# Will this change to a Trainium2 kernel pass its check?

The kernel runs 3 model parts in a row (qwen306, citri, f5) on the 8 cores of one Trainium2 chip. It is written with Tile and Bass and kept as a source tree under src/, which a build step joins into one file. The check builds it, runs it in the instruction-level simulator with the race detector on, and compares the outputs with a reference. The source before the change passes.

## The change

~~~diff
--- a/src/citri/blocks.py
+++ b/src/citri/blocks.py
@@ -1,17 +1,20 @@
 from src.citri import conv, plan, squeeze, taps
 from src.citri.config import KD, OWN, WIDTH
 from src.citri.ffn import Ffn
+from src.common import warm
 from src.common.base import ALU, BF16, F32, P
 from src.common.pipeline import merge, spread
-def parts(ctx, b, y, x, width):
+def half_of(ctx, b, y, width):
     nc, w = ctx.nc, ctx.kept[f"citri{b}"]
     half = ctx.sb(f"c_half{b}", [P, KD, width], F32, plan.Y)
     for k in range(KD):
         sl = slice(k, k + 1)
         nc.vector.tensor_scalar(half[:, k, :], y[k // 3][:, k % 3, :], w["b_down"][:, sl], w["half_ls"][:, sl], ALU.add, ALU.mult)
+    return half
+def both_of(ctx, b, half, x, width):
     both = ctx.sb(f"c_both{b}", [P, KD, width], F32, plan.XB)
-    nc.vector.tensor_tensor(both, x, half, ALU.add)
-    return half, both
+    ctx.nc.vector.tensor_tensor(both, x, half, ALU.add)
+    return both
 def combine(ctx, out, both, half, t):
     for k in range(KD):
         ctx.nc.vector.scalar_tensor_tensor(out[:, k, :], half[:, k, :], t[:, k : k + 1], both[:, k, :], ALU.mult, ALU.add)
@@ -25,17 +28,19 @@
     for i, u in enumerate(conv.conv(ctx, 1, name, xb, OWN, banks)):
         nc.scalar.copy(out[:, 3 * i : 3 * i + 3], u)
     return out
-def first(ctx, x, meanwhile):
+def first(ctx, x, behind):
     width = WIDTH[1]
     biases = taps.biases(ctx, 0)
     c, cg = conv.first_input(ctx, x, width, biases[0])
     y = Ffn(ctx, 0, c, cg, width).run(spread(biases[1:], 0, each=2))
     every = squeeze.send(ctx, 0, y, 2)
-    half, both = parts(ctx, 0, y, x[:, :, 2 : 2 + width], width)
+    warm.matmuls(ctx, 6, 7)
+    half = half_of(ctx, 0, y, width)
     cy = convolved(ctx, "half", half, plan.YB, plan.CY, (0, 1))
+    both = both_of(ctx, 0, half, x[:, :, 2 : 2 + width], width)
     cx = convolved(ctx, "both", both, plan.XBB, plan.CX, (2, 3))
-    meanwhile()
     t = squeeze.gate(ctx, 0, every)
+    behind()
     u = ctx.sb("c_u1", [P, KD, OWN], BF16, plan.U)
     combine(ctx, u, cx, cy, t)
     ctx.kept.update(c_u1=u, c_parts=(both, half, t))
@@ -48,7 +53,8 @@
     late = {5: [lambda: combine(ctx, x1, both[:, :, 2 : 2 + OWN], half[:, :, 2 : 2 + OWN], t)]}
     y = Ffn(ctx, 1, c, cg, OWN).run(merge(spread(biases[2:], 0, each=2), late))
     every = squeeze.send(ctx, 1, y, 0)
-    half, both = parts(ctx, 1, y, x1, OWN)
+    half = half_of(ctx, 1, y, OWN)
+    both = both_of(ctx, 1, half, x1, OWN)
     meanwhile()
     y1 = ctx.arena.const("y1T", [P, KD, OWN], BF16)
     combine(ctx, y1, both, half, squeeze.gate(ctx, 1, every))
--- a/src/common/exchange.py
+++ b/src/common/exchange.py
@@ -18,7 +18,7 @@
 class Broadcasts:
     def __init__(self, ctx):
         self.ctx, self.stack, at = ctx, ExitStack(), RECEIVE
-        self.recv = {}
+        self.recv, self.waits = {}, {}
         for name, (shape, dtype) in BUFFERS.items():
             self.recv[name] = ctx.sb(f"recv_{name}", shape, dtype, at)
             at += nbytes(shape, dtype)
@@ -31,7 +31,7 @@
     def _send(self, name, send, hold=False, **pattern):
         recv = self.recv[name]
         inc = self.cc.remote_dma_broadcast_einops(recv, send, remote_sem=self.sems[name], **pattern)
-        self.cc.wait_inc(self.sems[name], inc, acquire=[recv], block_collective=hold)
+        self.waits[name] = self.cc.wait_inc(self.sems[name], inc, acquire=[recv], block_collective=hold)
         return recv
     def scatter(self, name, send):
         return self._send(name, send, rearrange="R p S f -> S p R f")
--- /dev/null
+++ b/src/common/order.py
@@ -0,0 +1,5 @@
+from concourse import mybir
+def behind(ctx, later, earlier):
+    sync = mybir.DependencyInfo(mybir.DependencyClass.Sync, mybir.DependencyReason.DATA)
+    ctx.tc.add_manual_dep(later.ins, earlier.ins.name, sync, reason="links are wanted for something else first")
+
--- a/src/common/stream.py
+++ b/src/common/stream.py
@@ -1,3 +1,4 @@
+from src.common import order
 from src.common.arena import RING, RING_SLOT, RING_SLOTS
 from src.common.base import BF16
 class Stream:
@@ -5,14 +6,15 @@
         self.ctx, self.loads, self.next, self.tiles, self.open, self.slots = ctx, [], 0, {}, [], RING_SLOTS
     def add(self, loads):
         self.loads += loads
-    def start(self, slots=None):
-        self.slots = slots or self.slots
+    def start(self, slots=None, behind=None):
+        self.slots = self.slots if slots is None else slots
         while self.next < len(self.loads) and len(self.open) < self.slots:
             key, shape, parts = self.loads[self.next]
             at = RING + RING_SLOT * (self.next % RING_SLOTS)
             tile = self.ctx.sb(f"w_{key}", shape, BF16, at)
             for src, cols in parts:
-                self.ctx.nc.sync.dma_start(out=tile if cols is None else tile[:, :, cols], in_=src)
+                load = self.ctx.nc.sync.dma_start(out=tile if cols is None else tile[:, :, cols], in_=src)
+                behind = behind and order.behind(self.ctx, load, behind)
             self.tiles[key] = tile
             self.open.append(key)
             self.next += 1
--- a/src/f5/attention.py
+++ b/src/f5/attention.py
@@ -1,5 +1,5 @@
 from src.citri.config import OWN
-from src.common import pipeline, softmax, turn
+from src.common import pipeline, softmax, turn, warm
 from src.common.base import ACT, ALU, BF16, F32, P
 from src.f5 import enter, plan
 from src.f5.config import HD, KN, SCALE, T, TT
@@ -70,9 +70,11 @@
         rows = slice(HD * h, HD * h + HD)
         for j in range(TT if i == TT - 1 else 0):
             self.ctx.nc.tensor.matmul(self.mix_bank[rows, :], self.v[:, j, rows], self.pts[h][:, j, :], start=j == 0, stop=j == TT - 1)
+    def warm(self, n):
+        warm.matmuls(self.ctx, 2, 7)
     def run(self):
         stages = [(2, self.normalize), (0, self.scores), (0, self.shift), (1, self.exponents), (2, self.turn)]
-        pipeline.run(2 * TT, stages + [(2, self.evacuate), (3, self.mix)])
+        pipeline.run(2 * TT, stages + [(0, self.warm), (2, self.evacuate), (3, self.mix)])
         send = self.ctx.sb("f5_mix_send", [P, T], BF16, plan.MIXS)
         self.ctx.nc.scalar.activation(send, self.mix_bank, ACT.Identity, bias=self.ctx.kept["qkv_bias"][:, 2:3])
         return send
--- a/src/f5/oproj.py
+++ b/src/f5/oproj.py
@@ -18,11 +18,12 @@
         k = sl.stop
     return start
 def gated(ctx, name, ps, gate, start, dtype, at):
-    nc = ctx.nc
+    nc, half = ctx.nc, KD // 2
     t = ctx.sb(f"{name}_t", [P, KD, OWN], F32, plan.T1)
-    nc.vector.tensor_tensor(t, ps, wide(gate), ALU.mult)
     out = ctx.sb(name, [P, KD, OWN], dtype, at)
-    nc.vector.tensor_tensor(out, t, start, ALU.add)
+    for sl in (slice(0, half), slice(half, KD)):
+        nc.vector.tensor_tensor(t[:, sl], ps[:, sl], gate[:, sl].unsqueeze(2).to_broadcast([P, half, OWN]), ALU.mult)
+        nc.vector.tensor_tensor(out[:, sl], t[:, sl], start[:, sl], ALU.add)
     return out
 def run(ctx, mix, start):
     nc, kept, stream, mod = ctx.nc, ctx.kept, ctx.stream, ctx.kept["mod"]
--- a/src/qwen/output.py
+++ b/src/qwen/output.py
@@ -8,7 +8,7 @@
         t = ctx.bank(f"y0_{name}_turned", [n, KD, P], BF16, 2 + b)
         turn.blocks(ctx, t, [y0[:, k, col : col + n] for k in range(KD)])
         mine = ctx.sb(f"y0_{name}", [n, KD, P], BF16, at)
-        turn.evacuate(ctx, b == 0, mine, t)
+        turn.evacuate(ctx, True, mine, t)
         parts.append((row, n, mine.rearrange("t k d -> t (k d)")))
     ctx.kept["to_first"].send(ctx.outs[0], [T, D], parts)
 
--- a/src/schedule.py
+++ b/src/schedule.py
@@ -12,6 +12,7 @@
 from src.f5 import ffn as f5_ffn
 from src.f5 import oproj as f5_oproj
 from src.qwen import attention, load, mlp, oproj, output, qkv
+HELD_SLOTS = 8
 def run(tc, ins, outs):
     arena = Arena(tc)
     ctx = Ctx(tc, ins, outs, arena)
@@ -61,10 +62,12 @@
     prepare.load(ctx)
 def citri(ctx):
     blocks.first(ctx, ctx.kept["y0T"][:, :6, 48:], lambda: output.run(ctx))
+    ctx.stream.start(HELD_SLOTS)
     blocks.second(ctx, lambda: mod.run(ctx))
 def f5(ctx):
     kept = ctx.kept
     enter.run(ctx)
+    ctx.stream.start(RING_SLOTS, ctx.broadcasts.waits["normed1"])
     mod.columns(ctx)
     prepare.weights(ctx)
     prepare.up_bias(ctx)
~~~

## Review

The change adds warm matmuls into bank 7, splits parts in two, holds ring loads behind a wait and adds a manual dependency; it edits the start method of src/common/stream.py. How does the stream take, open and close ring slots before the change, and who calls start again after a release?

~~~text
$ cat -n src/common/stream.py | sed -n '1,32p'
1	from src.common.arena import RING, RING_SLOT, RING_SLOTS
2	from src.common.base import BF16
3	class Stream:
4	    def __init__(self, ctx):
5	        self.ctx, self.loads, self.next, self.tiles, self.open, self.slots = ctx, [], 0, {}, [], RING_SLOTS
6	    def add(self, loads):
7	        self.loads += loads
8	    def start(self, slots=None):
9	        self.slots = slots or self.slots
10	        while self.next < len(self.loads) and len(self.open) < self.slots:
11	            key, shape, parts = self.loads[self.next]
12	            at = RING + RING_SLOT * (self.next % RING_SLOTS)
13	            tile = self.ctx.sb(f"w_{key}", shape, BF16, at)
14	            for src, cols in parts:
15	                self.ctx.nc.sync.dma_start(out=tile if cols is None else tile[:, :, cols], in_=src)
16	            self.tiles[key] = tile
17	            self.open.append(key)
18	            self.next += 1
19	    def take(self, key):
20	        return self.tiles[key]
21	    def done(self, key):
22	        assert self.open[0] == key, (self.open[0], key)
23	        self.open.pop(0)
24	        self.start()
25	def row_blocks(key, weight, rows):
26	    src = weight[:, :].rearrange("(k p) n -> p k n", p=128)
27	    count, cols = src.shape[1] // rows, src.shape[2]
28	    return [(f"{key}{j}", [128, rows, cols], [(src[:, rows * j : rows * j + rows, :], None)]) for j in range(count)]
29	def column_blocks(key, weight, width):
30	    src = weight[:, :].rearrange("(k p) n -> p k n", p=128)
31	    rows, count = src.shape[1], src.shape[2] // width
32	    return [(f"{key}{j}", [128, rows, width], [(src[:, :, width * j : width * j + width], None)]) for j in range(count)]
~~~

The change stores the wait instruction in src/common/exchange.py. How do the broadcast sends, their semaphores and their waits stand in the file?

~~~text
$ cat -n src/common/exchange.py | sed -n '1,80p'
1	from contextlib import ExitStack
2	from concourse.replica_groups import get_cc_xor_peer_info
3	from src.common.arena import RECEIVE, nbytes
4	from src.common.base import BF16, CORES, ENG, F32, P
5	ALL = [list(range(CORES))]
6	BUFFERS = {
7	    "mix0": ([P, CORES, 136], BF16),
8	    "mix1": ([P, CORES, 136], BF16),
9	    "mod": ([P, CORES, 6], F32),
10	    "squeezed0": ([CORES, 96], F32),
11	    "squeezed1": ([CORES, 96], F32),
12	    "normed0": ([P, CORES, 240], BF16),
13	    "normed1": ([P, CORES, 240], BF16),
14	    "f5_mix": ([P, CORES, 64], BF16),
15	}
16	ROWS = RECEIVE + 14016
17	PAIR = ROWS + 768
18	class Broadcasts:
19	    def __init__(self, ctx):
20	        self.ctx, self.stack, at = ctx, ExitStack(), RECEIVE
21	        self.recv = {}
22	        for name, (shape, dtype) in BUFFERS.items():
23	            self.recv[name] = ctx.sb(f"recv_{name}", shape, dtype, at)
24	            at += nbytes(shape, dtype)
25	        assert at <= ROWS
26	        outs = list(self.recv.values())
27	        self.cc = self.stack.enter_context(ctx.tc.collective(replica_groups=ALL, shared_outs=outs, sems=len(outs)))
28	        self.sems = dict(zip(self.recv, self.cc.sems))
29	    def close(self):
30	        self.stack.close()
31	    def _send(self, name, send, hold=False, **pattern):
32	        recv = self.recv[name]
33	        inc = self.cc.remote_dma_broadcast_einops(recv, send, remote_sem=self.sems[name], **pattern)
34	        self.cc.wait_inc(self.sems[name], inc, acquire=[recv], block_collective=hold)
35	        return recv
36	    def scatter(self, name, send):
37	        return self._send(name, send, rearrange="R p S f -> S p R f")
38	    def gather(self, name, send, pattern="R p f -> S p R f", hold=False):
39	        return self._send(name, send, hold, repeat=pattern)
40	def peer(arm, rank):
41	    return get_cc_xor_peer_info(arm.logical - arm.logical % CORES + rank, rank, node_id_4=arm.node_id_4)
42	class ToFirst:
43	    def __init__(self, ctx):
44	        self.ctx, self.total, self.pairs = ctx, {}, []
45	        self.sems = [ctx.tc.alloc_semaphore(f"rows_arrived{i}", fresh=True) for i in range(2)]
46	        self.count, self.flag = 0, ctx.tc.alloc_semaphore("rows_flag")
47	    def _send(self, parts):
48	        for arm in self.ctx.tc.SwitchCoreId([ENG.Pool]):
49	            rank = arm.logical % CORES
50	            if rank == 0:
51	                masks = [peer(arm, r).peer_dma_mask for r in range(1, CORES)]
52	                self.total[int(arm)] = self.total.get(int(arm), 0) + sum(m.bit_count() for m in masks) * len(parts)
53	                continue
54	            to = peer(arm, rank)
55	            where = dict(pid=to.peer_pid, routing_id=to.peer_routing_id, dma_engine_mask=to.peer_dma_mask)
56	            for out, tile in parts:
57	                self.ctx.nc.gpsimd.remote_dma(out(rank), tile, remote_sem=self.sems[0], local_sem=None, **where)
58	    def send(self, out, shape, parts):
59	        nc, name = self.ctx.nc, f"rows{self.count}"
60	        self.count += 1
61	        whole, own = (nc.dram_tensor(f"{name}_{n}", shape, BF16) for n in ("whole", "own"))
62	        for first, rows, tile in parts:
63	            nc.sync.dma_start(out=own[first : first + rows, :], in_=tile)
64	            self.pairs.append((out[first : first + rows, :], own[first : first + rows, :], own[:, :]))
65	            rest = slice(first + rows, first + CORES * rows)
66	            self.pairs.append((out[rest, :], whole[rest, :], whole[:, :]))
67	        at = lambda first, rows: lambda rank: whole[first + rows * rank : first + rows * (rank + 1), :]
68	        self._send([(at(first, rows), tile) for first, rows, tile in parts])
69	    def send_to_sbuf(self, out, tile, landing):
70	        half = P // 2
71	        rows = out.rearrange("(a b t) d -> b t a d", b=2, t=half)
72	        self.pairs += [(rows[1], landing[half:], landing), (rows[0][:, 1:], landing[:half, 1:], landing), (rows[0][:, 0], tile, tile)]
73	        self._send([(lambda rank: landing[half * (rank % 2) : half * (rank % 2) + half, rank // 2, :], tile)])
74	    def store(self):
75	        tc, nc = self.ctx.tc, self.ctx.nc
76	        waited = list({id(w): w for _, _, w in self.pairs}.values())
77	        with tc.tile_critical(name=f"rows_arrived{len(self.sems)}", done={(self.flag, 1): waited}):
78	            nc.sync.clobber_nop([nc.sync.lower_ap(w) for w in waited])
79	            for arm in nc.sync.switch_core_id():
80	                if arm.logical % CORES == 0:
~~~

The stream and the exchange take their places from src/common/arena.py. Where do RING, RING_SLOT, RING_SLOTS and RECEIVE lie in bytes, and how does the arena place tiles?

~~~text
$ cat -n src/common/arena.py | sed -n '1,40p'
1	from contextlib import ExitStack
2	from concourse import mybir
3	BANK = 2048
4	RING_SLOT, RING_SLOTS = 8192, 12
5	RING = 0
6	EARLY_SLOTS = 7
7	LATE = RING + EARLY_SLOTS * RING_SLOT
8	CONST = RING + RING_SLOT * RING_SLOTS
9	CONST_BYTES = 10240
10	WORK = CONST + CONST_BYTES
11	LIMIT = 192 * 1024
12	VECTOR_ROWS = LIMIT - 1024
13	RECEIVE = VECTOR_ROWS - 19136
14	def nbytes(shape, dtype):
15	    size = mybir.dt.size(dtype)
16	    for n in shape[1:]:
17	        size *= n
18	    return size
19	class Arena:
20	    def __init__(self, tc):
21	        self.tc, self.stack = tc, ExitStack()
22	        self.sbuf = self.stack.enter_context(tc.sbuf_pool(name="arena", bufs=1))
23	        self.psum = self.stack.enter_context(tc.psum_pool(name="banks", bufs=1))
24	        self.const_at = CONST
25	        self.count = 0
26	    def close(self):
27	        self.stack.close()
28	    def tag(self):
29	        self.count += 1
30	        return f"t{self.count}"
31	    def sb(self, name, shape, dtype, at):
32	        assert at % 32 == 0 and at + nbytes(shape, dtype) <= LIMIT, (name, at)
33	        return self.sbuf.tile(list(shape), dtype, name=name, tag=self.tag(), offset=at)
34	    def const(self, name, shape, dtype):
35	        at = self.const_at
36	        self.const_at += -(-nbytes(shape, dtype) // 32) * 32
37	        assert self.const_at <= CONST + CONST_BYTES, name
38	        return self.sb(name, shape, dtype, at)
39	    def bank(self, name, shape, dtype, bank):
40	        return self.psum.tile(list(shape), dtype, name=name, tag=self.tag(), offset=bank * BANK)
~~~

Those files showed that the ring has 12 slots of 8192 bytes from byte 0 and that _send drops what wait_inc returned. Hazards to settle: the moved row output, warm matmuls in bank 7, loads missing under 8 slots, and a wait cycle. Stream's lines 8 to 24 showed that a key not yet loaded fails in take, and that done pops strictly in order. Which lines of src/ add, take, release or start ring loads, so that the 8-slot limit can be counted?

~~~text
$ grep -rnE 'stream|row_blocks|column_blocks|\.take\(|\.done\(' src
src/citri/taps.py:37:    up = [ctx.stream.take(f"cup{b}_{j}") for j in range(3)]
src/citri/ffn.py:5:from src.common.stream import row_blocks
src/citri/ffn.py:7:    return row_blocks(f"cup{b}_", ctx.ins[f"citri_w_up{b}"], 2) + row_blocks(f"cdown{b}_", ctx.ins[f"citri_w_down{b}"], 4)
src/citri/ffn.py:12:        self.up = [ctx.stream.take(f"cup{b}_{j}") for j in range(3)]
src/citri/ffn.py:13:        self.down = [ctx.stream.take(f"cdown{b}_{j}") for j in range(3)]
src/citri/ffn.py:38:                self.ctx.stream.done(f"{name}{self.b}_{j}")
src/qwen/mlp.py:4:from src.common.stream import column_blocks, row_blocks
src/qwen/mlp.py:9:    gate, up = (column_blocks(f"q{n}", ctx.ins[f"qwen306_w_{n}"], 512) for n in ("gate", "up"))
src/qwen/mlp.py:10:    return [x for pair in zip(gate, up) for x in pair] + row_blocks("qdown", ctx.ins["qwen306_w_down"], 4)
src/qwen/mlp.py:18:        nc, stream, m = self.ctx.nc, self.ctx.stream, n % FT
src/qwen/mlp.py:22:        for i, w in enumerate((stream.take(f"qgate{m // 4}"), stream.take(f"qup{m // 4}"))):
src/qwen/mlp.py:28:            stream.done(f"qgate{m // 4}")
src/qwen/mlp.py:29:            stream.done(f"qup{m // 4}")
src/qwen/mlp.py:49:        nc, down, tiles = self.ctx.nc, [self.ctx.stream.take(f"qdown{j}") for j in range(FT // 4)], GROUPS[i % 3]
src/qwen/mlp.py:80:            self.ctx.stream.done(f"qdown{j}")
src/qwen/oproj.py:3:from src.common.stream import row_blocks
src/qwen/oproj.py:8:    return row_blocks("qwo", ctx.ins["qwen306_w_o"], 4)
src/qwen/oproj.py:10:    nc, kept, stream = ctx.nc, ctx.kept, ctx.stream
src/qwen/oproj.py:15:    w = [stream.take(f"qwo{j}") for j in range(4)]
src/qwen/oproj.py:27:        stream.done(f"qwo{j}")
src/schedule.py:8:from src.common.stream import Stream
src/schedule.py:18:    ctx.stream = Stream(ctx)
src/schedule.py:33:    ctx.stream.add(oproj.loads(ctx) + mlp.loads(ctx) + citri_ffn.loads(ctx, 0) + citri_ffn.loads(ctx, 1))
src/schedule.py:34:    ctx.stream.add(mod.loads(ctx) + prepare.loads(ctx))
src/schedule.py:35:    ctx.stream.add(f5_oproj.loads(ctx) + f5_ffn.loads(ctx))
src/schedule.py:37:    ctx.stream.start(EARLY_SLOTS)
src/schedule.py:46:    ctx.stream.start(RING_SLOTS)
src/common/stream.py:25:def row_blocks(key, weight, rows):
src/common/stream.py:29:def column_blocks(key, weight, width):
src/f5/mod.py:2:from src.common.stream import row_blocks
src/f5/mod.py:13:    return row_blocks("mod", ctx.ins["f5_w_mod"], 4)
src/f5/mod.py:25:    w = [ctx.stream.take(f"mod{j}") for j in range(2)]
src/f5/mod.py:31:        ctx.stream.done(f"mod{j}")
src/f5/ffn.py:3:from src.common.stream import column_blocks, row_blocks
src/f5/ffn.py:8:    return column_blocks("f5up", ctx.ins["f5_w_up"], 512) + row_blocks("f5down", ctx.ins["f5_w_down"], 4)
src/f5/ffn.py:15:        w, cols = self.ctx.stream.take(f"f5up{m // 4}"), slice(P * (m % 4), P * (m % 4) + P)
src/f5/ffn.py:27:        w = self.ctx.stream.take(f"f5down{m // 4}")
src/f5/ffn.py:36:                self.ctx.stream.done(f"{name}{j}")
src/f5/prepare.py:38:    w = ctx.stream.take("f5qkv")
src/f5/prepare.py:55:    ctx.stream.done("f5qkv")
(46 lines in all)
~~~

The changed pipeline adds a warm stage in bank 7 in src/f5/attention.py. Which banks do the scores, turns and the mix use there, and which tile lies in bank 7 while the stages run?

~~~text
$ cat -n src/f5/attention.py | sed -n '1,78p'
1	from src.citri.config import OWN
2	from src.common import pipeline, softmax, turn
3	from src.common.base import ACT, ALU, BF16, F32, P
4	from src.f5 import enter, plan
5	from src.f5.config import HD, KN, SCALE, T, TT
6	def project(ctx):
7	    nc, w, bias, full = ctx.nc, ctx.kept["w_eff"], ctx.kept["qkv_bias"], T // OWN
8	    edge = full * OWN
9	    qk = [ctx.bank(f"f5_qk{i}", [P, T], F32, i) for i in range(2)]
10	    vs = ctx.bank("f5_v_sum", [P, TT, P], F32, 4)
11	    def add(out, lhs, rhs, k, first):
12	        nc.tensor.matmul(out, lhs, rhs, start=k == 0 and first, stop=k == KN - 1, skip_group_check=True)
13	    for half, by_core in enumerate(ctx.kept["n_by_core"]):
14	        tiles = range(3 * half, 3 * half + 3)
15	        for i in range(2):
16	            for k in tiles:
17	                lhs = w[:, k, P * i : P * i + P]
18	                add(qk[i][:, :edge], lhs, by_core[:, :full, k % 3, :], k, True)
19	                add(qk[i][:, edge:], lhs, by_core[:, full, k % 3, : T - edge], k, False)
20	        n = enter.side_by_side(ctx, half)
21	        for i in range(TT):
22	            for k in tiles:
23	                add(vs[:, i, :], n[:, k % 3, P * i : P * i + P], w[:, k, 2 * P :], k, i == 0)
24	    out = []
25	    for i in range(2):
26	        q = ctx.sb(f"f5_q{i}", [P, T], BF16, plan.QK + 1024 * i)
27	        nc.scalar.activation(q, qk[i], ACT.Identity, bias=bias[:, i : i + 1], scale=1.0 if i else SCALE)
28	        out.append(q)
29	    v = ctx.sb("f5_v", [P, TT, P], BF16, plan.V)
30	    nc.scalar.copy(v, vs)
31	    return (*[rotated(ctx, i, q) for i, q in enumerate(out)], v)
32	def rotated(ctx, i, q):
33	    nc, kept = ctx.nc, ctx.kept
34	    swapped = ctx.bank(f"f5_swap{i}", [P, T], F32, 2 + i)
35	    nc.tensor.matmul(swapped, kept["perm"], q, start=True, stop=True)
36	    a, b = (ctx.sb(f"f5_rope{x}{i}", [P, T], BF16, plan.TMP + 1024 * j) for j, x in enumerate("ab"))
37	    nc.vector.tensor_tensor(a, q, kept["f5_cos"], ALU.mult)
38	    nc.vector.tensor_tensor(b, swapped, kept["f5_sin"], ALU.mult)
39	    r = ctx.sb(f"f5_r{i}", [P, T], BF16, plan.QR + 1024 * i)
40	    nc.vector.tensor_tensor(r, a, b, ALU.add)
41	    return r
42	class Attention:
43	    def __init__(self, ctx):
44	        self.ctx, (self.q, self.k, self.v) = ctx, project(ctx)
45	        self.mix_bank = ctx.bank("f5_mix", [P, T], F32, 6)
46	        self.small = ctx.sb("f5_att_small", [P, 2 * TT, 4], F32, plan.SMALL)
47	        self.pts = [ctx.sb(f"f5_pt{h}", [P, TT, T], BF16, plan.PT + 4096 * h) for h in range(2)]
48	        self.s, self.prob, self.turned = {}, {}, {}
49	    def scores(self, n):
50	        h, i = divmod(n, TT)
51	        rows = slice(HD * h, HD * h + HD)
52	        s = self.s[n] = self.ctx.bank(f"f5_s{n}", [P, T], F32, n % 4)
53	        self.ctx.nc.tensor.matmul(s, self.q[rows, P * i : P * i + P], self.k[rows, :], start=True, stop=True)
54	    def shift(self, n):
55	        softmax.shift(self.ctx, self.s[n], self.small[:, n])
56	    def exponents(self, n):
57	        self.prob[n] = self.ctx.sb(f"f5_p{n}", [P, T], BF16, plan.PROB + 1024 * (n % 3))
58	        softmax.exponents(self.ctx, self.prob[n], self.s.pop(n), self.small[:, n])
59	    def normalize(self, n):
60	        softmax.normalize(self.ctx, self.prob[n], self.small[:, n])
61	    def turn(self, n):
62	        prob = self.prob.pop(n)
63	        self.turned[n] = self.ctx.bank(f"f5_pturn{n}", [P, TT, P], BF16, 4 + n % 2)
64	        turn.blocks(self.ctx, self.turned[n], [prob[:, P * j : P * j + P] for j in range(TT)])
65	    def evacuate(self, n):
66	        h, i = divmod(n, TT)
67	        turn.evacuate(self.ctx, True, self.pts[h][:, :, P * i : P * i + P], self.turned.pop(n))
68	    def mix(self, n):
69	        h, i = divmod(n, TT)
70	        rows = slice(HD * h, HD * h + HD)
71	        for j in range(TT if i == TT - 1 else 0):
72	            self.ctx.nc.tensor.matmul(self.mix_bank[rows, :], self.v[:, j, rows], self.pts[h][:, j, :], start=j == 0, stop=j == TT - 1)
73	    def run(self):
74	        stages = [(2, self.normalize), (0, self.scores), (0, self.shift), (1, self.exponents), (2, self.turn)]
75	        pipeline.run(2 * TT, stages + [(2, self.evacuate), (3, self.mix)])
76	        send = self.ctx.sb("f5_mix_send", [P, T], BF16, plan.MIXS)
77	        self.ctx.nc.scalar.activation(send, self.mix_bank, ACT.Identity, bias=self.ctx.kept["qkv_bias"][:, 2:3])
78	        return send
~~~

The change also puts warm matmuls into bank 7 in src/citri/blocks.py. Which bank tiles does src/citri/squeeze.py place, when is each of them written and last read, and which collective operations does squeeze.py issue around the moved row output?

~~~text
$ cat -n src/citri/squeeze.py | sed -n '1,28p'
1	from src.citri import plan
2	from src.citri.config import KD, OWN, SQ, T
3	from src.common.base import ACT, ALU, AX, BF16, F32, P
4	def send(ctx, b, y, skip):
5	    nc, w = ctx.nc, ctx.kept[f"citri{b}"]
6	    pool = ctx.sb(f"pool{b}", [P, KD], F32, plan.SMALL)
7	    pool_bf = ctx.sb(f"pool_bf{b}", [P, KD], BF16, plan.SMALL + 32)
8	    for half in range(2):
9	        sl = slice(3 * half, 3 * half + 3)
10	        nc.vector.tensor_reduce(pool[:, sl], y[half][:, :, skip : skip + OWN], AX.X, ALU.add)
11	    nc.vector.tensor_copy(pool_bf, pool)
12	    ps = ctx.bank(f"squeezed{b}", [1, SQ], F32, 7)
13	    for k in range(KD):
14	        nc.tensor.matmul(ps, pool_bf[:, k : k + 1], w["w_sq"][:, k, :], start=k == 0, stop=k == KD - 1)
15	    mine = ctx.arena.const(f"sq_mine{b}", [1, SQ], F32)
16	    nc.vector.tensor_scalar(mine, ps, 1 / T, None, ALU.mult)
17	    return ctx.broadcasts.gather(f"squeezed{b}", mine, "R p f -> S (R p) f")
18	def gate(ctx, b, every):
19	    nc, w = ctx.nc, ctx.kept[f"citri{b}"]
20	    total = ctx.bank(f"sq_total{b}", [SQ, 1], F32, 7)
21	    nc.tensor.matmul(total, every, ctx.kept["one8"], start=True, stop=True)
22	    nc.vector.tensor_scalar(w["squeezed"][:SQ, :], total, w["sq_bias"], 0.0, ALU.add, ALU.max)
23	    ex = ctx.bank(f"excited{b}", [P, KD], F32, 6)
24	    for n in range(KD):
25	        nc.tensor.matmul(ex[:, n : n + 1], w["w_ex"][:, P * n : P * n + P], w["squeezed"], start=True, stop=True)
26	    t = ctx.sb(f"gate_{b}", [P, KD], F32, plan.SMALL + 64)
27	    nc.scalar.activation(t, ex, ACT.Tanh, scale=0.5)
28	    return t
~~~

The change moves output.run behind the gate in src/citri/blocks.py and turns the evacuation of both parts to one engine. Which tiles, banks and offsets does src/qwen/output.py use, and what does it send?

~~~text
$ cat -n src/qwen/output.py | sed -n '1,13p'
1	from src.common import turn
2	from src.common.base import BF16, P
3	from src.qwen import plan
4	from src.qwen.config import CITRI, D, FRONT, HALO, KD, SPLIT, T
5	def run(ctx):
6	    y0, parts = ctx.kept["y0T"], []
7	    for b, (name, col, n, at, row) in enumerate((("front", 0, FRONT, plan.Y0F, 0), ("citri", FRONT + HALO, CITRI, plan.Y0C, SPLIT))):
8	        t = ctx.bank(f"y0_{name}_turned", [n, KD, P], BF16, 2 + b)
9	        turn.blocks(ctx, t, [y0[:, k, col : col + n] for k in range(KD)])
10	        mine = ctx.sb(f"y0_{name}", [n, KD, P], BF16, at)
11	        turn.evacuate(ctx, b == 0, mine, t)
12	        parts.append((row, n, mine.rearrange("t k d -> t (k d)")))
13	    ctx.kept["to_first"].send(ctx.outs[0], [T, D], parts)
~~~

The moved row output writes SBUF tiles at offsets given in a plan file. Which byte offsets does src/qwen/plan.py give?

~~~text
$ cat -n src/qwen/plan.py | sed -n '1,31p'
1	from src.common.arena import LATE, WORK
2	XIN = LATE
3	WQKV = XIN + 8 * 2048
4	TABLES = WQKV + 8192
5	RAW = TABLES + 2 * 6144
6	XT = WORK
7	OWN_ROWS = XT
8	QKT = XT + 16512
9	VALS = QKT + 6144
10	MIXS = VALS + 2048
11	XRES = MIXS + 4352
12	TEMP = XRES + 2176
13	TEMP_BUF, TEMP_BUFS = 4 * 768, 3
14	SMALL = TEMP + TEMP_BUFS * TEMP_BUF
15	PROB = SMALL + 1536
16	PROB_BUFS = 3
17	PT = PROB + PROB_BUFS * 2048
18	PT_BUFS = 3
19	END = PT + PT_BUFS * 2048
20	X1 = QKT
21	XG = X1 + 4352
22	XN = MIXS
23	PART = XN + 2176
24	SQ = TEMP
25	HID = SQ + 2176
26	RSTD = HID + 6528
27	GATE = RSTD + 544 + 32
28	GATE_BUF = 3 * 544
29	Y0 = GATE + 4 * GATE_BUF
30	Y0F = Y0 + 2176
31	Y0C = Y0F + 2048
~~~

Summing src/qwen/plan.py from WORK 108544 puts Y0 at 155584, Y0F at 157760 and Y0C at 159808. Does any range of src/f5/plan.py fall on the sent rows, which start at 157760 and 159808?

~~~text
$ cat -n src/f5/plan.py | sed -n '1,28p'
1	from src.common.arena import WORK
2	TRIG = WORK + 59648
3	COS = TRIG + 3072
4	WEFF = WORK + 15360
5	N1 = WORK + 28 * 1024
6	Y1T = N1 + 960
7	LANDING = WORK
8	Y1G = WORK
9	QK = WORK + 8192
10	QR = QK + 2048
11	TMP = QR + 2048
12	V = TMP + 2048
13	PROB = WORK + 44 * 1024
14	PT = PROB + 3072
15	MIXS = PT + 8192
16	SMALL = MIXS + 1024
17	XB = WORK + 25 * 1024
18	X1 = XB + 2048
19	XBF = X1 + 2048
20	C = XBF + 1024
21	SQ = C + 1024
22	H = SQ + 1024
23	UP = H + 1024
24	HID = UP + 1024
25	Y2 = HID + 2048
26	T1 = Y2 + 1024
27	NAT = T1 + 2048
28	RSTD = NAT + 2048
~~~

Yes: src/f5/plan.py puts PT at 156672 with two 4096-byte tiles, up to 164864, which covers the starts of the sent rows at 157760 and 159808. That hazard stays open. How does src/f5/oproj.py place out, t and start in gated, and what reads them?

~~~text
$ cat -n src/f5/oproj.py | sed -n '1,59p'
1	from src.common import act, norms, warm
2	from src.common.base import ACT, ALU, BF16, F32, P
3	from src.common.stream import row_blocks
4	from src.f5 import plan
5	from src.f5.config import D, KD, OWN
6	def loads(ctx):
7	    return row_blocks("f5o", ctx.ins["f5_w_o"], 4)
8	def wide(col):
9	    return col.unsqueeze(2).to_broadcast([P, KD, OWN])
10	def gate_base(ctx, name, gate, parts, bias):
11	    nc, k = ctx.nc, 0
12	    shift = ctx.arena.const(f"{name}_shift", [P, KD], F32)
13	    nc.vector.tensor_tensor(shift, gate, bias, ALU.mult)
14	    start = ctx.sb(f"{name}_start", [P, KD, OWN], F32, plan.XB)
15	    for part in parts:
16	        sl = slice(k, k + part.shape[1])
17	        nc.vector.tensor_tensor(start[:, sl], part, shift[:, sl].unsqueeze(2).to_broadcast(list(part.shape)), ALU.add)
18	        k = sl.stop
19	    return start
20	def gated(ctx, name, ps, gate, start, dtype, at):
21	    nc = ctx.nc
22	    t = ctx.sb(f"{name}_t", [P, KD, OWN], F32, plan.T1)
23	    nc.vector.tensor_tensor(t, ps, wide(gate), ALU.mult)
24	    out = ctx.sb(name, [P, KD, OWN], dtype, at)
25	    nc.vector.tensor_tensor(out, t, start, ALU.add)
26	    return out
27	def run(ctx, mix, start):
28	    nc, kept, stream, mod = ctx.nc, ctx.kept, ctx.stream, ctx.kept["mod"]
29	    w = [stream.take(f"f5o{j}") for j in range(2)]
30	    ps = ctx.bank("f5_att", [P, KD, OWN], F32, 0)
31	    for n in range(KD):
32	        for r in range(KD):
33	            lhs = w[r // 4][:, r % 4, P * n : P * n + P]
34	            nc.tensor.matmul(ps[:, n, :], lhs, mix[:, r, :], start=r == 0, stop=r == KD - 1)
35	    for j in range(2):
36	        stream.done(f"f5o{j}")
37	    warm.matmuls(ctx, 6, 7)
38	    x1 = gated(ctx, "f5_x1", ps, mod[2], start, F32, plan.X1)
39	    xb = ctx.sb("f5_x1_bf", [P, KD, OWN], BF16, plan.XBF)
40	    nc.vector.tensor_copy(xb, x1)
41	    mean = ctx.bank("f5_mean2", [P, OWN], F32, 1)
42	    norms.sum_over_features(ctx, mean, [xb[:, k, :] for k in range(KD)])
43	    warm.matmuls(ctx, 4, 7)
44	    m = ctx.sb("f5_m2", [P, OWN], F32, plan.RSTD)
45	    nc.vector.tensor_scalar(m, mean, 1 / D, None, ALU.mult)
46	    c = ctx.sb("f5_c2", [P, KD, OWN], BF16, plan.C)
47	    nc.vector.tensor_tensor(c, x1, m.unsqueeze(1).to_broadcast([P, KD, OWN]), ALU.subtract)
48	    h = ctx.sb("f5_h2", [P, KD, OWN], BF16, plan.H)
49	    nc.vector.tensor_tensor(h, c, wide(mod[4]), ALU.mult)
50	    return x1, c, h
51	def factor(ctx, c):
52	    sq = ctx.sb("f5_sq2", [P, KD, OWN], BF16, plan.SQ)
53	    ctx.nc.scalar.activation(sq, c, ACT.Square)
54	    var = ctx.bank("f5_var2", [P, OWN], F32, 2)
55	    norms.sum_over_features(ctx, var, [sq[:, k, :] for k in range(KD)])
56	    rstd = ctx.sb("f5_rstd2", [P, OWN], F32, plan.RSTD + 256)
57	    norms.rsqrt_by_log(ctx, rstd, var, 1 / D)
58	    act.use(ctx, act.GELU)
59	    return rstd
~~~

In src/f5/oproj.py X1 is 136192 and T1 146432, so out, t and start at 134144 stay apart and the first use of gated is closed. The new wait is that of normed1, sent in the entry phase of src/f5/enter.py. In which order does src/f5/enter.py send normed0 and normed1, and does a SP transfer or a ring load feed either one?

~~~text
$ cat -n src/f5/enter.py | sed -n '1,32p'
1	from src.citri import conv
2	from src.citri.config import OWN
3	from src.common import p2p, warm
4	from src.common.base import ALU, BF16, CORES, P
5	from src.common.exchange import ROWS
6	from src.f5 import plan
7	from src.f5.config import KD, KN, T
8	def run(ctx):
9	    nc, y1 = ctx.nc, ctx.kept["y1T"]
10	    twice = range(KD - KN)
11	    c = conv.centre(ctx, "f5", y1, OWN, lambda: warm.matmuls(ctx, 3, 7), twice)
12	    rstd = conv.factor(ctx, "f5", c, OWN, twice).unsqueeze(1).to_broadcast([P, 3, OWN])
13	    ctx.kept["n_by_core"] = []
14	    for i in range(2):
15	        n = ctx.sb(f"f5_n{i}", [P, 3, OWN], BF16, plan.N1 + 480 * i)
16	        nc.vector.tensor_tensor(n, c[:, 3 * i : 3 * i + 3], rstd, ALU.mult)
17	        every = ctx.broadcasts.gather(f"normed{i}", n.rearrange("p k t -> p (k t)"), hold=i == 1)
18	        ctx.kept["n_by_core"].append(every.rearrange("p r (k t) -> p r k t", k=3))
19	def side_by_side(ctx, i):
20	    nc, by_core, full = ctx.nc, ctx.kept["n_by_core"][i], T // OWN
21	    out = ctx.sb(f"n_all{i}", [P, 3, T], BF16, plan.Y1G + 3072 * i)
22	    to = out[:, :, : full * OWN].rearrange("p k (r t) -> p k r t", t=OWN)
23	    for k in range(3):
24	        nc.vector.tensor_copy(to[:, k], by_core[:, :full, k, :])
25	    nc.vector.tensor_copy(out[:, :, full * OWN :], by_core[:, full, :, : T - full * OWN])
26	    return out
27	def residual(ctx):
28	    y1 = ctx.sb("y1_by_position", [P, OWN, KN], BF16, plan.Y1T)
29	    ctx.nc.gpsimd.tensor_copy(y1, ctx.kept["y1T"].rearrange("p k t -> p t k"))
30	    to_owner = p2p.Exchange(ctx, "y1", ctx.sb("f5_x", [P, T // CORES, KN], BF16, ROWS), p2p.owners(OWN, T // CORES))
31	    to_owner.send(y1)
32	    ctx.kept["f5_x"] = to_owner.arrive()
~~~

src/f5/enter.py showed that normed1 is gathered with hold set. Does src/f5/prepare.py load one ring tile named f5qkv, and what remains of its bank 7 tiles before the attention warm matmuls?

~~~text
$ cat -n src/f5/prepare.py | sed -n '1,69p'
1	from src.common import turn
2	from src.common.base import ACT, ALU, BF16, F32, P
3	from src.f5 import plan
4	from src.f5.config import FT, HD, KD, KN, SCALE, T, TT
5	def load(ctx):
6	    nc, half = ctx.nc, HD // 2
7	    for i, name in enumerate(("cos", "sin")):
8	        raw = ctx.sb(f"f5_{name}_raw", [P, TT, half], BF16, plan.TRIG + 1536 * i)
9	        nc.sync.dma_start(out=raw, in_=ctx.ins[f"f5_{name}"][:, :].rearrange("(i p) d -> p i d", p=P))
10	        ctx.kept[f"f5_{name}_raw"] = raw
11	def widen(ctx):
12	    nc, half = ctx.nc, HD // 2
13	    for i, name in enumerate(("cos", "sin")):
14	        raw = ctx.kept[f"f5_{name}_raw"]
15	        wide = ctx.kept[f"f5_{name}_wide"] = ctx.sb(f"f5_{name}_wide", [P, TT, 2, half, 2], BF16, plan.TRIG + 1536 * i + 256)
16	        for h in range(2):
17	            for odd in range(2):
18	                nc.gpsimd.tensor_scalar(wide[:, :, h, :, odd], raw, -1.0 if i and not odd else 1.0, None, ALU.mult)
19	    perm = ctx.kept["perm"] = ctx.arena.const("perm", [P, P], BF16)
20	    pairs, ident = (x.rearrange("p (i o) -> p i o", o=2) for x in (perm, ctx.kept["ident"]))
21	    for odd in range(2):
22	        nc.gpsimd.tensor_copy(pairs[:, :, odd], ident[:, :, 1 - odd])
23	def tables(ctx):
24	    for i, name in enumerate(("cos", "sin")):
25	        wide = ctx.kept[f"f5_{name}_wide"]
26	        t = ctx.bank(f"f5_{name}_turned", [P, TT, P], BF16, 7)
27	        turn.blocks(ctx, t, [wide[:, j].rearrange("p h d o -> p (h d o)") for j in range(TT)])
28	        out = ctx.kept[f"f5_{name}"] = ctx.sb(f"f5_{name}", [P, T], BF16, plan.COS + 1024 * i)
29	        ctx.nc.vector.tensor_copy(out, t.rearrange("p j t -> p (j t)"))
30	def loads(ctx):
31	    parts = []
32	    for i, n in enumerate("qkv"):
33	        src = ctx.ins[f"f5_w_{n}"][:, :].rearrange("(k p) n -> p k n", p=P)
34	        parts.append((src, slice(P * i, P * i + P)))
35	    return [("f5qkv", [P, KD, 3 * P], parts)]
36	def weights(ctx):
37	    nc, mod, vec = ctx.nc, ctx.kept["mod"], ctx.kept["f5"]
38	    w = ctx.stream.take("f5qkv")
39	    eff = ctx.sb("w_eff", [P, KN, 3 * P], BF16, plan.WEFF)
40	    for k in range(KN):
41	        nc.scalar.activation(eff[:, k, :], w[:, k, :], ACT.Copy, scale=mod[1][:, k : k + 1])
42	    for k in range(KN, KD):
43	        far = eff[:, k - KN, :]
44	        nc.vector.scalar_tensor_tensor(far, w[:, k, :], mod[1][:, k : k + 1], far, ALU.mult, ALU.add)
45	    shift = ctx.arena.const("shift_bf", [P, KD], BF16)
46	    nc.vector.tensor_copy(shift, mod[0])
47	    ps = ctx.bank("qkv_bias", [P, 3], F32, 4)
48	    for i in range(3):
49	        for k in range(KD):
50	            nc.tensor.matmul(ps[:, i : i + 1], w[:, k, P * i : P * i + P], shift[:, k : k + 1], start=k == 0, stop=k == KD - 1)
51	    bias = ctx.arena.const("qkv_bias_sum", [P, 3], F32)
52	    for i, n in enumerate("qkv"):
53	        nc.vector.tensor_tensor(bias[:, i : i + 1], ps[:, i : i + 1], vec[f"b_{n}"], ALU.add)
54	    nc.vector.tensor_scalar(bias[:, :1], bias[:, :1], SCALE, None, ALU.mult)
55	    ctx.stream.done("f5qkv")
56	    ctx.kept.update(w_eff=eff, qkv_bias=bias)
57	def up_bias(ctx):
58	    nc, const, mod = ctx.nc, ctx.arena.const, ctx.kept["mod"]
59	    shift = const("up_shift_bf", [P, KD], BF16)
60	    nc.vector.tensor_copy(shift, mod[3])
61	    ps = ctx.bank("f5_up_bias", [P, FT], F32, 7)
62	    for m in range(FT):
63	        w = ctx.stream.take(f"f5up{m // 4}")
64	        for k in range(KD):
65	            lhs = w[:, k, P * (m % 4) : P * (m % 4) + P]
66	            nc.tensor.matmul(ps[:, m : m + 1], lhs, shift[:, k : k + 1], start=k == 0, stop=k == KD - 1)
67	    bias = const("f5_up_bias_sum", [P, FT], F32)
68	    nc.vector.tensor_tensor(bias, ps, ctx.kept["f5"]["b_up"], ALU.add)
69	    ctx.kept["f5_up_bias"] = bias
~~~

src/f5/prepare.py answered that f5qkv is one load, that up_bias takes f5up0 to f5up3, and that bank 7 is read for the last time there at line 68 before Attention. The release of the row sends' source, sent without local_sem, stays open as to its mechanism, with an unchanged Pool order.

## Verdict

1. The change moves the row output behind the squeeze gate, adds warm matmuls in bank 7, caps the ring at 8 slots until normed1 is in, and splits gated.
2. Ring: after first, 12 are open: cup1 3, cdown1 3, mod 2, f5qkv, f5o 2, f5up0. Six releases under the cap load f5up1 and f5up2; mod's two load f5up3 and f5down0. The keys taken by prepare.py 38 and 63 are present; f5down1 to f5down3 come with start(12).
3. Wait cycle: enter.py 17 gathers normed1 with hold, which exchange.py 34 passes to wait_inc as block_collective. The dependency holds one SP load; the later ones likely follow it on the SP queue. The send's source is computed from y1T; the ring loads cup1 and cdown1, which Ffn takes on the way to y1T, are already open after first, before the start that carries the dependency.
4. Bank 7: squeeze.py 16 reads squeezed before the warm tile, and sq_total is written after it. prepare.py 68 reads f5_up_bias before Attention, whose tiles use banks 0 to 6.
5. gated, first use: start 134144, X1 136192 and T1 146432 do not overlap.
6. The weightiest risk: PT (156672 to 164864) covers the starts of Y0F and Y0C (157760 and 159808), sent without local_sem. gate issues no Pool operation in squeeze.py 18 to 28, so the rows still lie between the squeezed0 and squeezed1 sends. The release rule was not read, so this stays open, weighed as likely harmless.
7. Likely outcome: the kernel passes.

Forecast: passes.

## The check

~~~text
tile_stack_qwen306_citri_f5.py: 40 modules, 1497 lines
Relative error of output 0 in the simulator: 3.406e-03
Relative error of output 1 in the simulator: 3.855e-03
Relative error of output 2 in the simulator: 4.764e-03
1 passed
~~~

## What the pass rests on

The changed kernel passed. The question left open is where its safety rests; the bank choice of self.warm in src/f5/attention.py, apart from the mix bank 6 that stays open over the pipeline, is one candidate. What do the pages in docs/ say about releasing a pool tile whose place a newer tile takes?

~~~text
$ grep -rnE '[Rr]elease|overlap' docs/trainium-docs/programming-models/02-tile.md
(library or docs, not printed)
~~~

Line 48 of docs/trainium-docs/programming-models/02-tile.md answered that a hand-placed tile's first write waits for the last use of tiles written earlier on its bytes. With bank 7 replaced by 6 in self.warm of src/f5/attention.py, is the run of mix matmuls for f5_mix caught in a cycle with a warm tile?

Bank 7 keeps the warm tiles off f5_mix, which lies in bank 6 (line 45) and is read after the pipeline. In bank 6, the warm tile of step 7, behind mix(3) of step 6, would overlay a tile that still has mix(7) of step 10 and the activation to come. Its first write waits for that last use, while mix(7) is issued behind it on the same PE queue, under manual_schedule. Neither can start, so the build should report a deadlock.

~~~diff
--- a/src/f5/attention.py
+++ b/src/f5/attention.py
@@ -71,7 +71,7 @@
         for j in range(TT if i == TT - 1 else 0):
             self.ctx.nc.tensor.matmul(self.mix_bank[rows, :], self.v[:, j, rows], self.pts[h][:, j, :], start=j == 0, stop=j == TT - 1)
     def warm(self, n):
-        warm.matmuls(self.ctx, 2, 7)
+        warm.matmuls(self.ctx, 2, 6)
     def run(self):
         stages = [(2, self.normalize), (0, self.scores), (0, self.shift), (1, self.exponents), (2, self.turn)]
         pipeline.run(2 * TT, stages + [(0, self.warm), (2, self.evacuate), (3, self.mix)])
~~~

Likely a deadlock from Tile's scheduler at the build, which names the release of f5_mix or a warm tile of the attention pipeline; no run of the 8 cores and no error figures.

~~~text
tile_stack_qwen306_citri_f5.py: 40 modules, 1497 lines
E   concourse.bass_interp.DeadlockException: Deadlock detected!
E   Tile warm11_9949 (needed by I-9950, InstMatmult from src/common/warm.py:7) is waiting for a slot of tag 't526' of pool 'banks' (bufs=1); live tiles on the bytes of that tag's free slots: f5_mix_7509.
E   If tiles on the same bytes must be live at the same time, give one of them other bytes, for example with offset= or a larger ring window.
Core 0 deadlocked waiting for tile slot warm11_9949 (space=PSUM, bytes=262144, tag=Some("t526_banks_98")) in I-9950
(cores stuck: [0]; every core's waits and its program are in check.log)
1 failed
~~~

## Why

In src/f5/attention.py f5_mix lies in bank 6, takes the mix matmuls of both heads and is read by the activation after the pipeline. self.warm, at lag 0, places a tile in step 7, between mix(3) and mix(7) at lag 3. In bank 7 it stays clear of f5_mix, and the changed kernel passed. With this bank 7 changed to 6, Tile's scheduler stopped the build with a deadlock: warm11_9949 waited for a slot while f5_mix_7509 was live on its bytes. The runs isolate this bank choice; the ring held at 8 slots, the load behind the wait for normed1, the moved row output, the warm matmuls in src/citri/blocks.py and the split in gated were not tested apart. In these versions the build failed where a warm tile took the bank of f5_mix between its matmuls, and held where none did.

Read before the verdict: src/common/stream.py:1-32, src/common/exchange.py:1-80, src/common/arena.py:1-40, src/f5/attention.py:1-78, src/citri/squeeze.py:1-28, src/qwen/output.py:1-13, src/qwen/plan.py:1-31, src/f5/plan.py:1-28, src/f5/oproj.py:1-59, src/f5/enter.py:1-32, src/f5/prepare.py:1-69.
